# Will this change to a Trainium2 kernel pass its check?

The kernel runs 3 model parts in a row (eva02, sana, gemma270) on the 8 cores of one Trainium2 chip. It is written with Tile and Bass and kept as a source tree under src/, which a build step joins into one file. The check builds it, runs it in the instruction-level simulator with the race detector on, and compares the outputs with a reference. The source before the change passes.

## The change

~~~diff
--- a/src/gemma270/ffn.py
+++ b/src/gemma270/ffn.py
@@ -48,11 +48,11 @@
     m.bank_free(done, 7)
     L.parts_at = m.exchange.spread("parts", L.parts, flat, [done], repeat="R p c -> S p R c")
 def add_parts(m, L):
-    v, dve = m.nc.vector, m.dve
-    dve.wait(L.parts_at)
-    for n in (4, 2):
-        dve.wait(dve.mark(v.tensor_tensor(L.parts[:, 0:n, :], L.parts[:, 0:n, :], L.parts[:, n : 2 * n, :], OP.add)))
-    L.sum_at = dve.mark(v.tensor_tensor(L.fin.rearrange("p k n -> p (k n)"), L.parts[:, 0, :], L.parts[:, 1, :], OP.add))
+    m.pe.wait(L.parts_at)
+    m.bank_wait(3)
+    for r in range(8):
+        inst = m.nc.tensor.matmul(m.psum.bank(3, 80), m.const["eye"], L.parts[:, r, :], start=r == 0, stop=r == 7)
+    L.sum_at = m.pe.mark(inst)
 def residual_rows(m, L):
     t = m.nc.tensor
     m.dve.wait(L.all_at)
@@ -70,9 +70,13 @@
     return m.pe.mark(inst)
 def finish(m, L):
     v, dve = m.nc.vector, m.dve
-    done = rms.square(m, L.sq[:, 0:80], L.fin.rearrange("p k n -> p (k n)"), L.sum_at)
+    total = m.psum.bank(3, 80)
+    m.act.wait(L.sum_at)
+    done = m.act.mark(m.nc.scalar.activation(L.sq[:, 0:80], total, ACT.Square, bias=m.const["zero"][:, 0:1]))
+    dve.wait(done)
     sq = L.sq[:, 0:80].rearrange("p (k n) -> p k n", n=N)
-    gained = dve.mark(v.tensor_tensor(L.fin, L.fin, tables.one_plus(L, 3, N), OP.mult))
+    gained = dve.mark(v.tensor_tensor(L.fin, total.rearrange("p (k n) -> p k n", n=N), tables.one_plus(L, 3, N), OP.mult))
+    m.bank_free(gained, 3)
     r, ready = rms.by_token(m, L, 4, [sq[:, k, :] for k in range(C.KT)], C.D, 2, done)
     m.pe.wait(gained)
     turned = to_rows(m, L.fin, 6)
--- a/src/gemma270/plan.py
+++ b/src/gemma270/plan.py
@@ -38,13 +38,13 @@
         self.h2 = w.put("h2", [128, C.KT, C.TOKENS], BF16)
         self.gelu = w.put("gelu", [128, 2, C.TOKENS], FP32)
         self.hid = w.put("hid", [128, 2, C.TOKENS], BF16)
-        self.part = w.put("part", [128, C.KT, C.TOKENS], FP32)
+        self.part = w.put("part", [128, C.KT, C.TOKENS], BF16)
         self.fin = w.put("fin", [128, C.KT, C.TOKENS], FP32)
         self.xs = w.put("xs", [128, C.KT, C.TOKENS], FP32)
         self.xrow = w.put("xrow", [128, C.D], FP32)
         self.rows = w.put("rows", [128, C.D], BF16)
         self.all = m.exchange.box("g_all", [128, 8, C.KT, 2], FP32)
-        self.parts = m.exchange.box("g_parts", [128, 8, C.KT * C.TOKENS], FP32)
+        self.parts = m.exchange.box("g_parts", [128, 8, C.KT * C.TOKENS], BF16)
 def cols():
     n = lambda x: "gemma270_" + x
     return [(n("g_a"), 5), (n("g_a2"), 5), (n("g_m"), 5), (n("g_m2"), 5), (n("g_qn"), 2), (n("g_kn"), 2), (n("cos"), 1), (n("sin"), 1)]
--- a/src/sana/layer.py
+++ b/src/sana/layer.py
@@ -19,9 +19,8 @@
     ffn.clear_old(m, L)
     project.project(m, L)
     back = beside_norm()
-    warm.keep(m, 1, 3)
     project.close(m, L)
-    warm.keep(m, 1, 2, L.m2.joined)
+    warm.keep(m, 3, 3, L.m2.joined)
     project.turned(m, L, cols)
     back()
     m.stream.hold("s_down1", L.peer_at)
--- a/src/schedule.py
+++ b/src/schedule.py
@@ -80,17 +80,18 @@
             turn_keys((3, 4), (6, 7), m.act, m.act)()
         sana.to_state(m, S, scols, rows, beside_norm, lambda: gemma_tables.build(m, G, gcols))
     with m.section("sana_from_state"):
-        sana.from_state(m, S, scols, rows, lambda: turn_keys([5], [7], m.act))
+        sana.from_state(m, S, scols, rows, lambda: turn_keys((5, 6, 7), (7, 1, 2), m.dve, m.dve, m.dve))
         m.stream.issue()
-        turn_keys((6, 7, 8, 9), (3, 7, 4, 5), m.act, m.dve, m.act, m.dve)()
+        last_keys = turn_keys((8, 9), (6, 7), m.act, m.act)
     with tc.manual_schedule(engines={mybir.EngineType.SP}):
-        last_layer(m, E, S, G, outs, there, y0_all, y1_all)
-def last_layer(m, E, S, G, outs, there, y0_all, y1_all):
+        last_layer(m, E, S, G, outs, there, y0_all, y1_all, last_keys)
+def last_layer(m, E, S, G, outs, there, y0_all, y1_all, last_keys):
     nc, wait = m.nc, m.exchange
     with m.section("y0_there"):
         wait.await_at_first(there[0], y0_all)
     store(nc, m.pid, outs[0], y0_all, E.y)
     with m.section("gemma270_scores"):
+        last_keys()
         m.preload("Exp")
         there.append(wait.to_first("y1", y1_all, S.y, S.y_at))
         gemma.to_scores(m, G, S.y_at)
~~~

## Review

The diff moves the sum of L.parts in add_parts from the vector engine to matmuls into bank 3, with parts now BF16. This look reads src/gemma270/ffn.py around both hunks: who writes L.part, who frees bank 3 before add_parts, and what follows in finish?

~~~text
$ cat -n src/gemma270/ffn.py | sed -n '1,80p'
1	from concourse import mybir
2	from src.gemma270 import config as C, rms, tables
3	OP = mybir.AluOpType
4	ACT = mybir.ActivationFunctionType
5	N = C.TOKENS
6	ROW_BANKS = ((0, 0, 512), (1, 512, 640))
7	def norm(m, L):
8	    v, dve = m.nc.vector, m.dve
9	    sq = L.sq[:, 0:80].rearrange("p (k b r) -> p r k b", k=C.KT, b=2)
10	    done = rms.square(m, sq, L.all, L.all_at)
11	    r, ready = rms.rstd(m, L, 3, [L.sq[:, N * k : N * k + N] for k in range(C.KT)], C.D, 4, done)
12	    tmp = L.tmp[:, 0:80].rearrange("p (k n) -> p k n", n=N)
13	    dst = tmp.rearrange("p k (b r) -> p k r b", b=2)
14	    src = L.all.rearrange("p r k b -> p k r b")
15	    for k in range(C.KT):
16	        gained = dve.mark(v.tensor_scalar(dst[:, k, :, :], src[:, k, :, :], L.one_plus[:, 10 + k : 11 + k], None, OP.mult))
17	    dve.wait(gained, ready)
18	    L.h2_at = dve.mark(v.tensor_tensor(L.h2, tmp, r.unsqueeze(1).to_broadcast([128, 5, N]), OP.mult))
19	    m.bank_free(L.h2_at, 5)
20	def gate_up(m, L):
21	    t = m.nc.tensor
22	    m.pe.wait(L.h2_at)
23	    marks = []
24	    for bank, w in ((0, m.stream.use("g_vg", 1)), (6, m.stream.use("g_up"))):
25	        m.bank_wait(bank)
26	        for j in range(2):
27	            for k in range(C.KT):
28	                inst = t.matmul(m.psum.bank(bank)[:, j * N : (j + 1) * N], w[:, k, j * 128 : (j + 1) * 128], L.h2[:, k, :], start=k == 0, stop=k == C.KT - 1)
29	        marks.append(m.pe.mark(inst))
30	    flat = L.gelu.rearrange("p j n -> p (j n)")
31	    m.act.wait(marks[0])
32	    done = m.act.mark(m.nc.scalar.activation(flat, m.psum.bank(0, 2 * N), ACT.Gelu_apprx_tanh, bias=m.const["zero"][:, 0:1]))
33	    m.bank_free(done, 0)
34	    m.dve.wait(done, marks[1])
35	    L.hid_at = m.dve.mark(m.nc.vector.tensor_tensor(L.hid.rearrange("p j n -> p (j n)"), flat, m.psum.bank(6, 2 * N), OP.mult))
36	    m.bank_free(L.hid_at, 6)
37	def down(m, L):
38	    t, v, dve = m.nc.tensor, m.nc.vector, m.dve
39	    w = m.stream.use("g_o1d", 1)
40	    m.pe.wait(L.hid_at)
41	    m.bank_wait(7)
42	    for j in range(C.KT):
43	        for k in range(2):
44	            inst = t.matmul(m.psum.bank(7)[:, j * N : (j + 1) * N], w[:, k, j * 128 : (j + 1) * 128], L.hid[:, k, :], start=k == 0, stop=k == 1)
45	    dve.wait(m.pe.mark(inst))
46	    flat = L.part.rearrange("p k n -> p (k n)")
47	    done = dve.mark(v.tensor_copy(flat, m.psum.bank(7, 80)))
48	    m.bank_free(done, 7)
49	    L.parts_at = m.exchange.spread("parts", L.parts, flat, [done], repeat="R p c -> S p R c")
50	def add_parts(m, L):
51	    v, dve = m.nc.vector, m.dve
52	    dve.wait(L.parts_at)
53	    for n in (4, 2):
54	        dve.wait(dve.mark(v.tensor_tensor(L.parts[:, 0:n, :], L.parts[:, 0:n, :], L.parts[:, n : 2 * n, :], OP.add)))
55	    L.sum_at = dve.mark(v.tensor_tensor(L.fin.rearrange("p k n -> p (k n)"), L.parts[:, 0, :], L.parts[:, 1, :], OP.add))
56	def residual_rows(m, L):
57	    t = m.nc.tensor
58	    m.dve.wait(L.all_at)
59	    dst = L.xs.rearrange("p k (b r) -> p k r b", b=2)
60	    m.pe.wait(m.dve.mark(m.nc.vector.tensor_copy(dst, L.all.rearrange("p r k b -> p k r b"))))
61	    m.act.wait(to_rows(m, L.xs, 4))
62	    for bank, a, b in ROW_BANKS:
63	        L.xrow_at = m.act.mark(m.nc.scalar.copy(L.xrow[0:N, a:b], m.psum.bank(4 + bank)[0:N, 0 : b - a]))
64	        m.bank_free(L.xrow_at, 4 + bank)
65	def to_rows(m, x, base):
66	    for bank, a, b in ROW_BANKS:
67	        m.bank_wait(base + bank)
68	        for k in range(a // 128, b // 128):
69	            inst = m.nc.tensor.transpose(m.psum.bank(base + bank)[0:N, k * 128 - a : k * 128 - a + 128], x[:, k, :], m.const["eye32"])
70	    return m.pe.mark(inst)
71	def finish(m, L):
72	    v, dve = m.nc.vector, m.dve
73	    done = rms.square(m, L.sq[:, 0:80], L.fin.rearrange("p k n -> p (k n)"), L.sum_at)
74	    sq = L.sq[:, 0:80].rearrange("p (k n) -> p k n", n=N)
75	    gained = dve.mark(v.tensor_tensor(L.fin, L.fin, tables.one_plus(L, 3, N), OP.mult))
76	    r, ready = rms.by_token(m, L, 4, [sq[:, k, :] for k in range(C.KT)], C.D, 2, done)
77	    m.pe.wait(gained)
78	    turned = to_rows(m, L.fin, 6)
79	    dve.wait(ready, turned, L.xrow_at)
80	    for bank, a, b in ROW_BANKS:
~~~

The vector tensor_copy on line 47 writes L.part and line 48 frees bank 7; these lines did not show who frees bank 3 before add_parts. Hazards: bank 3 shared or waiting, square's lost ordering, eye's dtype, BF16 rounding, moved arena bytes, key banks in schedule, dropped warm.keep. From rms.square and rms.rstd on lines 10 to 11 and 73 to 76: which banks and waits do they use?

~~~text
$ cat -n src/gemma270/rms.py | sed -n '1,50p'
1	from concourse import mybir
2	from src.gemma270 import config as C
3	OP = mybir.AluOpType
4	def square(m, out, x, after):
5	    m.dve.wait(after)
6	    return m.dve.mark(m.nc.vector.tensor_tensor(out, x, x, OP.mult))
7	def by_token(m, L, slot, pieces, width, bank, after, eps=C.EPS):
8	    t, v = m.nc.tensor, m.nc.vector
9	    pieces = [p if isinstance(p, tuple) else (p, m.const["ones32"]) for p in pieces]
10	    n = pieces[0][0].shape[1]
11	    m.pe.wait(after, m.const["ones_at"])
12	    m.bank_wait(bank)
13	    for i, (piece, column) in enumerate(pieces):
14	        inst = t.matmul(m.psum.bank(bank)[0:n, 0:1], piece, column[:, 0:1], start=i == 0, stop=i == len(pieces) - 1)
15	    m.dve.wait(m.pe.mark(inst))
16	    r = L.rstd[0:n, slot : slot + 1]
17	    mean = m.dve.mark(v.tensor_scalar(r, m.psum.bank(bank)[0:n, 0:1], 1.0 / width, eps, OP.mult, OP.add))
18	    m.bank_free(mean, bank)
19	    m.pool.wait(mean)
20	    return r, m.pool.mark(m.nc.gpsimd.tensor_tensor(r, r, m.const["minus_half"][0:n, 0:1], OP.pow))
21	def diagonal(m, L, slot, r, ready):
22	    n = r.shape[0]
23	    m.dve.wait(ready)
24	    return m.dve.mark(m.nc.vector.tensor_scalar(L.diag[0:n, slot, 0:n], m.const["eye32"][0:n, 0:n], r, None, OP.mult))
25	def to_all(m, L, slot, n, bank, ready):
26	    m.pe.wait(ready)
27	    m.bank_wait(bank)
28	    out = m.psum.bank(bank, n)
29	    return out, m.pe.mark(m.nc.tensor.matmul(out, m.const["ones32"][0:n, :], L.diag[0:n, slot, 0:n], start=True, stop=True))
30	def rstd(m, L, slot, pieces, width, bank, after, eps=C.EPS):
31	    r, ready = by_token(m, L, slot, pieces, width, bank, after, eps)
32	    return to_all(m, L, slot, r.shape[0], bank + 1, diagonal(m, L, slot, r, ready))
~~~

The rms lines show square waiting and running on the vector engine, and by_token calling bank_wait and bank_free on the bank it takes, which is 2 in finish. From m.bank_wait and m.bank_free on those lines and in the diff: what do they record in src/common/machine.py, the probable home, and how do waits on marks work?

~~~text
$ cat -n src/common/machine.py | sed -n '1,80p'
1	from contextlib import contextmanager
2	from concourse import mybir
3	from src.common import arena
4	class Lane:
5	    def __init__(self, tc, engine, name):
6	        self.e = engine
7	        self.sem = tc.alloc_semaphore(f"{name}_count")
8	        self.n, self.seen, self.section = 0, {}, None
9	    def enter(self, section):
10	        self.n, self.section = 0, section
11	        self.seen = {k: v for k, v in self.seen.items() if k[1] is None}
12	    def mark(self, inst):
13	        inst.then_inc(self.sem, 1)
14	        self.n += 1
15	        return (self.sem, self.n, self.section)
16	    @property
17	    def so_far(self):
18	        return (self.sem, self.n, self.section)
19	    def wait(self, *marks):
20	        for m in marks:
21	            if isinstance(m, list):
22	                self.wait(*m)
23	            elif m is not None and m[2] in (None, self.section):
24	                sem, value, section = m
25	                key = (id(sem), section)
26	                if self.seen.get(key, 0) < value:
27	                    self.e.wait_ge(sem, value)
28	                    self.seen[key] = value
29	class Batch:
30	    def __init__(self, tc, name):
31	        self.sem = tc.alloc_semaphore(name)
32	        self.n = 0
33	    def add(self, lane, out, in_):
34	        lane.e.dma_start(out=out, in_=in_).then_inc(self.sem, 16)
35	        self.n += 16
36	    @property
37	    def all(self):
38	        return (self.sem, self.n, None)
39	class Machine:
40	    def __init__(self, tc, ins):
41	        nc = tc.nc
42	        self.tc, self.nc, self.ins = tc, nc, ins
43	        self.pe = Lane(tc, nc.tensor, "pe")
44	        self.act = Lane(tc, nc.scalar, "act")
45	        self.dve = Lane(tc, nc.vector, "dve")
46	        self.pool = Lane(tc, nc.gpsimd, "pool")
47	        self.sp = Lane(tc, nc.sync, "sp")
48	        self.lanes = (self.pe, self.act, self.dve, self.pool, self.sp)
49	        self.sbuf = arena.Sbuf(nc)
50	        self.psum = arena.Psum(nc)
51	        self.const = {}
52	        self.stream = None
53	        self.exchange = None
54	    @contextmanager
55	    def section(self, name):
56	        done = {}
57	        for lane in self.lanes:
58	            lane.enter(name)
59	        self.psum.free = [None] * 8
60	        before = {i.name for i in self.nc.all_instructions()}
61	        with self.tc.tile_critical(name=name, done=done):
62	            self.also, self.named = {}, []
63	            yield self
64	            body = [i for i in self.nc.all_instructions() if i.name not in before]
65	            mine = [*self.sbuf.touched(body), self.psum.t[:], *self.named]
66	            for lane in self.lanes[:4]:
67	                if lane.n:
68	                    done[(lane.sem, lane.n)] = mine
69	            for (sem, value, _), tensors in self.also.items():
70	                done[(sem, value)] = tensors
71	    def preload(self, function):
72	        self.nc.scalar.preload_act_table(getattr(mybir.ActivationFunctionType, function))
73	    def bank_wait(self, bank):
74	        self.pe.wait(self.psum.free[bank])
75	    def bank_free(self, mark, *banks):
76	        for b in banks:
77	            self.psum.free[b] = mark
~~~

Lines 16 to 28 and 59 showed marks of another section being skipped and bank marks being reset on entering a section, so the last_keys closure, run in gemma270_scores, loses waits from sana_from_state unless the section boundary orders them. From turn_keys in the schedule hunk: what does src/schedule.py do around it, and in which section does each half run?

~~~text
$ cat -n src/schedule.py | sed -n '38,117p'
38	    rows = consts.Rows(m, shelf, 2496)
39	    strided = consts.Strided(m, shelf, "eva02_g_a", "eva02_b_a")
40	    with m.section("eva02"):
41	        consts.load(m, m.act)
42	        tokens.load_all(m, E, lambda: strided.load(m.sp))
43	        consts.build(m)
44	        for x in (cols, scols, gcols):
45	            x.clear()
46	        cols.load(m.sp)
47	        eva02.begin(m, E)
48	        eva02.fill(m, E)
49	        rows.clear()
50	        eva02.projections(m, E, cols, strided)
51	        hello = m.exchange.hello(E.arm_at["k", 1])
52	        attend.run(m, E)
53	        m.preload("Silu")
54	        small = [lambda: rows.load(m.sp, ROWS), lambda: scols.load(m.sp), lambda: gcols.load(m.sp), lambda: tokens.load_own(m, E)]
55	        for load, upto in zip(small, ("e_gate0", "e_up0", "e_gate1", "e_up1")):
56	            m.stream.issue(upto=upto)
57	            load()
58	        m.stream.issue(upto="e_up2")
59	        load_cache(m, G, "k", E.early_free)
60	        load_cache(m, G, "v", [], [0])
61	        m.sp.wait(hello)
62	        def turn_keys(groups, banks, *lanes):
63	            back = [cache.turn_keys(m, G, n, bank) for n, bank in zip(groups, banks)]
64	            return lambda: [write(lane) for write, lane in zip(back, lanes)]
65	        project.trade(m, E, rows, lambda: turn_keys((0, 1), (2, 3), m.dve, m.act)())
66	        scols.turn(4)
67	        gcols.turn(5)
68	        m.sp.wait(E.recv_at)
69	        m.stream.issue(upto="e_down3")
70	        with_half = lambda half, mark: norm_in.moments(m, S, half, mark)
71	        at_end = lambda: (sana_qkv.begin(m, rows, ("k", 0), ("k", 1)), warm.keep(m, 6, 3))
72	        eva02.rest(m, E, cols, rows, with_half, lambda: turn_keys([2], [7], m.act), at_end)
73	        load_cache(m, G, "v", [E.own_free], [1])
74	        m.stream.issue(upto="s_up0")
75	    with m.section("sana_to_state"):
76	        m.preload("Gelu_apprx_tanh")
77	        there = []
78	        def beside_norm():
79	            there.append(m.exchange.to_first("y0", y0_all, E.y, E.y_at))
80	            turn_keys((3, 4), (6, 7), m.act, m.act)()
81	        sana.to_state(m, S, scols, rows, beside_norm, lambda: gemma_tables.build(m, G, gcols))
82	    with m.section("sana_from_state"):
83	        sana.from_state(m, S, scols, rows, lambda: turn_keys([5], [7], m.act))
84	        m.stream.issue()
85	        turn_keys((6, 7, 8, 9), (3, 7, 4, 5), m.act, m.dve, m.act, m.dve)()
86	    with tc.manual_schedule(engines={mybir.EngineType.SP}):
87	        last_layer(m, E, S, G, outs, there, y0_all, y1_all)
88	def last_layer(m, E, S, G, outs, there, y0_all, y1_all):
89	    nc, wait = m.nc, m.exchange
90	    with m.section("y0_there"):
91	        wait.await_at_first(there[0], y0_all)
92	    store(nc, m.pid, outs[0], y0_all, E.y)
93	    with m.section("gemma270_scores"):
94	        m.preload("Exp")
95	        there.append(wait.to_first("y1", y1_all, S.y, S.y_at))
96	        gemma.to_scores(m, G, S.y_at)
97	    with m.section("y1_there"):
98	        wait.await_at_first(there[1], y1_all)
99	    store(nc, m.pid, outs[1], y1_all, S.y, 0, 80)
100	    with m.section("gemma270_values"):
101	        gemma.from_scores(m, G)
102	    with m.section("gemma270_rest"):
103	        m.preload("Gelu_apprx_tanh")
104	        gemma.rest(m, G)
105	        wait.settle()
106	    with m.section("tokens_there"):
107	        wait.pass_after(G.all_at, y1_all)
108	    store(nc, m.pid, outs[1], y1_all, S.y, 80, 128)
109	    nc.sync.dma_start(out=outs[2][:, :], in_=G.rows[0:16, :])
~~~

Lines 62 to 64 and 82 to 96 showed turn_keys calling cache.turn_keys at once and each write in the returned closure; with the change the first half stays in sana_from_state and the writes come in gemma270_scores after y0_there. From the name turn in cache.turn_keys: does src/common/turn.py, likely its helper, mark, wait and free the bank?

~~~text
$ cat -n src/common/turn.py | sed -n '1,45p'
1	from concourse import mybir
2	OP = mybir.AluOpType
3	ACT = mybir.ActivationFunctionType
4	def blocks(m, bank, sources, after=()):
5	    m.pe.wait(m.const["eye_at"], *after)
6	    m.bank_wait(bank)
7	    out = m.psum.half_words(bank)
8	    for i, src in enumerate(sources):
9	        n = src.shape[1]
10	        inst = m.nc.tensor.transpose(out[0:n, i * 128 : i * 128 + src.shape[0]], src, m.const["eye"][0 : src.shape[0], 0 : src.shape[0]])
11	    return m.pe.mark(inst)
12	def out_scaled(m, lane, bank, pieces, after):
13	    lane.wait(after)
14	    marks = []
15	    for at, dst, scale, bias, *rows in pieces:
16	        src = m.psum.half_words(bank)[rows[0] if rows else slice(0, 128), at : at + dst.shape[1]]
17	        if lane is m.act:
18	            inst = m.nc.scalar.activation(dst, src, ACT.Identity, bias=bias, scale=scale)
19	        else:
20	            inst = m.nc.vector.tensor_scalar(dst, src, scale, bias, OP.mult, OP.add)
21	        marks.append(lane.mark(inst))
22	    m.bank_free(marks[-1], bank)
23	    return marks
24	def out_plain(m, lane, dst, src, bank, after):
25	    lane.wait(after)
26	    inst = m.nc.scalar.copy(dst, src) if lane is m.act else m.nc.vector.tensor_copy(dst, src)
27	    mark = lane.mark(inst)
28	    m.bank_free(mark, bank)
29	    return mark
30	def normalized(m, moments, x, z, out, pieces, scale, bias, again=()):
31	    marks, done = {}, []
32	    for ks, _, _ in pieces:
33	        cols = slice(ks[0] * 128, ks[-1] * 128 + 128)
34	        done.append(moments.rows(z[:, cols], x[:, cols]))
35	    for (ks, bank, lane), ready in zip(pieces, done):
36	        turned = blocks(m, bank, [z[:, k * 128 : (k + 1) * 128] for k in ks], [ready])
37	        places = [(i, k) for i, k in enumerate(ks)] + [(ks.index(b), k) for b, k in again if b in ks]
38	        got = out_scaled(m, lane, bank, [(i * 128, out[:, k, :], scale(k), bias(k)) for i, k in places], turned)
39	        marks |= {k: mark for (_, k), mark in zip(places, got)}
40	    return [marks[k] for k in sorted(marks)]
~~~

The closure handling in src/schedule.py was shown, while the definition of cache.turn_keys was not. From turn_keys, warm.keep, eye and the bank numbers in the diff: where are cache.turn_keys, warm.keep, the eye constants, box and spread defined, and which lines use joined?

~~~text
$ grep -rnE 'def (turn_keys|keep|box|spread|to_scores|turned|close|project|put|touched)\b|"eye"|"eye32"|joined|turn\.|beside_norm|sum_at|parts_at|add_parts' src
src/sana/mix.py:33:        turned = turn.blocks(m, bank, [L.mix[:, k * 128 : (k + 1) * 128] for k in range(a, b)], [mark])
src/sana/mix.py:35:        L.mixT_at += [turn.out_plain(m, lane, L.mixT[:, a:b, :], src, bank, turned)] * (b - a)
src/sana/norm_in.py:9:def turned(m, L, cols):
src/sana/norm_in.py:13:    L.hT_at = turn.normalized(
src/sana/layer.py:3:def to_state(m, L, cols, rows, beside_norm, beside_state):
src/sana/layer.py:6:    beside_norm()
src/sana/layer.py:16:def from_state(m, L, cols, rows, beside_norm):
src/sana/layer.py:21:    back = beside_norm()
src/sana/layer.py:24:    warm.keep(m, 1, 2, L.m2.joined)
src/sana/project.py:11:        y = [(lo - a, m.const["eye"], L.y0[:, lo % C.Y_WIDTH : lo % C.Y_WIDTH + hi - lo]) for lo, hi in spans]
src/sana/project.py:13:def project(m, L):
src/sana/project.py:23:def close(m, L):
src/sana/project.py:25:def turned(m, L, cols):
src/sana/project.py:29:    L.h2T_at = turn.normalized(m, L.m2, L.x1, L.z, L.hT, pieces, lambda k: cols.col("sana_g_m", k), lambda k: cols.col("sana_b_m", k))
src/schedule.py:62:        def turn_keys(groups, banks, *lanes):
src/schedule.py:78:        def beside_norm():
src/schedule.py:81:        sana.to_state(m, S, scols, rows, beside_norm, lambda: gemma_tables.build(m, G, gcols))
src/common/turn.py:10:        inst = m.nc.tensor.transpose(out[0:n, i * 128 : i * 128 + src.shape[0]], src, m.const["eye"][0 : src.shape[0], 0 : src.shape[0]])
src/common/norm.py:19:    def close(self, eps):
src/common/norm.py:22:        self.joined = m.dve.mark(v.bn_aggr(self.mv, self.stats.rearrange("p a b -> p (a b)")))
src/common/norm.py:23:        self.ready = rsqrt(m, self.rstd, self.mv[:, 1:2], eps, self.joined)
src/common/warm.py:1:def keep(m, bank, count, *after):
src/common/arena.py:34:    def touched(self, instructions):
src/common/arena.py:41:    def put(self, name, shape, dtype):
src/common/consts.py:15:    c["eye32"] = c["raw"][:, 0:128]
src/common/consts.py:17:    c["eye"], c["swap"] = c["pair"][:, 0:128], c["pair"][:, 128:256]
src/common/consts.py:89:        done = m.pe.mark(m.nc.tensor.transpose(out, self.raw[0 : self.total, :], m.const["eye"][0 : self.total, 0 : self.total]))
src/common/dense.py:19:def turned(m, bank, lhs, rhs, tiles, ks, ready=lambda k: None):
src/common/exchange.py:19:    def box(self, name, shape, dtype):
src/common/exchange.py:28:    def spread(self, name, out, in_, after, **pattern):
src/common/pair.py:14:    out = [m.nc.tensor.matmul(m.psum.bank(base + i, b - a), m.const["eye"], box[:, a:b], start=False, stop=True, skip_group_check=True) for i, (a, b) in enumerate(spans)]
src/gemma270/layer.py:2:def to_scores(m, L, y1_at):
src/gemma270/layer.py:19:    ffn.add_parts(m, L)
src/gemma270/project.py:5:def project(m, L):
src/gemma270/rms.py:24:    return m.dve.mark(m.nc.vector.tensor_scalar(L.diag[0:n, slot, 0:n], m.const["eye32"][0:n, 0:n], r, None, OP.mult))
src/gemma270/ffn.py:49:    L.parts_at = m.exchange.spread("parts", L.parts, flat, [done], repeat="R p c -> S p R c")
src/gemma270/ffn.py:50:def add_parts(m, L):
src/gemma270/ffn.py:52:    dve.wait(L.parts_at)
src/gemma270/ffn.py:55:    L.sum_at = dve.mark(v.tensor_tensor(L.fin.rearrange("p k n -> p (k n)"), L.parts[:, 0, :], L.parts[:, 1, :], OP.add))
src/gemma270/ffn.py:69:            inst = m.nc.tensor.transpose(m.psum.bank(base + bank)[0:N, k * 128 - a : k * 128 - a + 128], x[:, k, :], m.const["eye32"])
(72 lines in all)
~~~

The turn.py lines showed blocks waiting for the bank and returning a mark, and out_plain freeing the bank; the grep showed no definition of cache.turn_keys. From turn_keys at src/schedule.py:63 and bank 3 in add_parts: where in src/gemma270 is turn_keys written, and which lines name 3 or call rms.rstd, rms.to_all, rms.by_token or warm helpers?

~~~text
$ grep -rnE '\b3\b|turn\.|turn_keys|half_words|BANKS|warm\.|rms\.(rstd|to_all|by_token)|keyT|ffn\.|return lambda|out_plain' src/gemma270
src/gemma270/layer.py:15:    ffn.norm(m, L)
src/gemma270/layer.py:16:    ffn.gate_up(m, L)
src/gemma270/layer.py:17:    ffn.down(m, L)
src/gemma270/layer.py:18:    ffn.residual_rows(m, L)
src/gemma270/layer.py:19:    ffn.add_parts(m, L)
src/gemma270/layer.py:20:    ffn.finish(m, L)
src/gemma270/project.py:18:    r, ready = rms.rstd(m, L, 2, [sq[:, k, :] for k in range(C.KT)], C.D, 3, done)
src/gemma270/plan.py:58:        Load("g_o1d", [(0, [128, 3, 640], ktiles(w["o"], 0, 640, (640, 1024))), (1920, [128, 2, 640], ktiles(w["down"], 0, 640))]),
src/gemma270/ffn.py:6:ROW_BANKS = ((0, 0, 512), (1, 512, 640))
src/gemma270/ffn.py:11:    r, ready = rms.rstd(m, L, 3, [L.sq[:, N * k : N * k + N] for k in range(C.KT)], C.D, 4, done)
src/gemma270/ffn.py:62:    for bank, a, b in ROW_BANKS:
src/gemma270/ffn.py:66:    for bank, a, b in ROW_BANKS:
src/gemma270/ffn.py:75:    gained = dve.mark(v.tensor_tensor(L.fin, L.fin, tables.one_plus(L, 3, N), OP.mult))
src/gemma270/ffn.py:76:    r, ready = rms.by_token(m, L, 4, [sq[:, k, :] for k in range(C.KT)], C.D, 2, done)
src/gemma270/ffn.py:80:    for bank, a, b in ROW_BANKS:
src/gemma270/cache.py:4:def turn_keys(m, L, group, bank):
src/gemma270/cache.py:7:    done = turn.blocks(m, bank, sources, [L.kv_at["k", b]])
src/gemma270/cache.py:8:    src = m.psum.half_words(bank, len(sources) * 128)
src/gemma270/cache.py:11:        L.keys_at = getattr(L, "keys_at", []) + [turn.out_plain(m, lane, dst, src, bank, done)]
src/gemma270/attend.py:24:    m.bank_wait(3)
src/gemma270/attend.py:25:    turned = m.psum.half_words(3)[0:8, 0:128]
src/gemma270/attend.py:28:    m.bank_free(done, 3)
src/gemma270/qkv.py:9:    ps = m.psum.half_words(0, 640).rearrange("p (k t) -> p k t", t=128)
src/gemma270/qkv.py:19:    tiles = [(views[0], i) for i in range(5)] + [(views[1], i) for i in range(3)] + [(views[2], i) for i in range(2)] + [(views[3], i) for i in range(2)]
src/gemma270/qkv.py:21:    m.bank_wait(3)
src/gemma270/qkv.py:24:            inst = t.matmul(m.psum.bank(3)[:, 2 * j : 2 * j + 2], w[:, k, i * 128 : (i + 1) * 128], L.h[:, k, :], start=k == 0, stop=k == C.KT - 1)
src/gemma270/qkv.py:35:    L.qkv_at = dve.mark(v.tensor_copy(L.qkv, m.psum.bank(3, 24).rearrange("p (j b) -> p j b", b=2)))
src/gemma270/qkv.py:38:    m.bank_free(L.qkv_at, 3)
src/gemma270/qkv.py:41:    r, ready = rms.rstd(m, L, 1, pieces, C.HEAD, 4, done, C.EPS * C.EPS)
src/gemma270/qkv.py:42:    cos = L.rot[:, 0, :, :].unsqueeze(3).to_broadcast([128, 5, 2, 2])
src/gemma270/qkv.py:58:    r, ready = rms.by_token(m, L, 0, [L.xsq[:, k, 0:2] for k in range(C.KT)], C.D, 1, L.xsq_at)
src/gemma270/qkv.py:61:    L.r, ready = rms.to_all(m, L, 0, 2, 2, L.r_diagonal)
~~~

The grep put turn_keys at src/gemma270/cache.py:4 with each write appended to L.keys_at on line 11; bank 3 is used in qkv.py and attend.py, and project.py:18 takes it through rms.rstd, freed by by_token. From attend.py:24 and keys_at: does the score code wait for the late key writes, and do banks 6 and 7 wait?

~~~text
$ cat -n src/gemma270/attend.py | sed -n '1,60p'
1	from concourse import mybir
2	from src.gemma270 import config as C
3	OP = mybir.AluOpType
4	ACT = mybir.ActivationFunctionType
5	T = C.TILES
6	def scores(m, L):
7	    t = m.nc.tensor
8	    m.pe.wait(L.q_at, *L.keys_at)
9	    m.bank_wait(6)
10	    for b in range(C.SEQS):
11	        for tile in range(T + 1):
12	            at = (b * (T + 1) + tile) * 4
13	            for f in range(2):
14	                keys = L.k[:, b, tile, f, :] if tile < T else L.k16[:, f, b : b + 1].to_broadcast([128, 128])
15	                inst = t.matmul(m.psum.bank(6)[:, at : at + 4], keys, L.q16[:, b, f, :], start=f == 0, stop=f == 1)
16	    L.s_at = m.pe.mark(inst)
17	def softmax(m, L):
18	    t, v, dve = m.nc.tensor, m.nc.vector, m.dve
19	    all_scores = m.psum.bank(6, 2 * (T + 1) * 4).rearrange("p (b t h) -> p b t h", t=T + 1, h=4)
20	    dve.wait(L.s_at)
21	    peak = L.peak.rearrange("p (b h) -> p b h", h=4)
22	    done = dve.mark(v.tensor_reduce(peak, all_scores.rearrange("p b t h -> p b h t"), mybir.AxisListType.X, OP.max))
23	    m.pe.wait(done)
24	    m.bank_wait(3)
25	    turned = m.psum.half_words(3)[0:8, 0:128]
26	    dve.wait(m.pe.mark(t.transpose(turned, L.peak, m.const["eye"])))
27	    done = dve.mark(v.tensor_reduce(L.top[0:8, 0:1], turned, mybir.AxisListType.X, OP.max))
28	    m.bank_free(done, 3)
29	    dve.wait(done)
30	    m.pe.wait(dve.mark(v.tensor_scalar(L.diag16[0:8, :], m.const["eye"][0:8, 0:8], L.top[0:8, 0:1], None, OP.mult)))
31	    m.bank_wait(7)
32	    dve.wait(m.pe.mark(t.matmul(m.psum.bank(7, 8), m.const["ones"][0:8, :], L.diag16[0:8, :], start=True, stop=True)))
33	    done = dve.mark(v.tensor_copy(L.sums, m.psum.bank(7, 8)))
34	    m.bank_free(done, 7)
35	    dve.wait(done)
36	    top = L.sums.rearrange("p (b h) -> p b h", h=4).unsqueeze(2).to_broadcast([128, 2, T + 1, 4])
37	    done = dve.mark(v.tensor_tensor(L.s, all_scores, top, OP.subtract))
38	    m.bank_free(done, 6)
39	    m.act.wait(done)
40	    flat = "p b t h -> p (b t h)"
41	    L.p_at = m.act.mark(m.nc.scalar.activation(L.p.rearrange(flat), L.s.rearrange(flat), ACT.Exp, bias=m.const["zero"][:, 0:1], scale=C.SCORE_SCALE))
42	def values(m, L):
43	    t, v, dve = m.nc.tensor, m.nc.vector, m.dve
44	    m.pe.wait(L.p_at, L.kv_at["v", 0], L.kv_at["v", 1])
45	    m.bank_wait(0)
46	    sums = m.psum.bank(0, 8 * T).rearrange("p (b t h) -> p b t h", t=T, h=4)
47	    for b in range(2):
48	        inst = t.matmul(sums[:, b, :, :], m.const["ones"], L.p[:, b, 0:T, :], start=True, stop=True)
49	    summed = m.pe.mark(inst)
50	    m.bank_wait(1)
51	    for b in range(2):
52	        for f in range(2):
53	            at = (b * 2 + f) * 4
54	            for tile in range(T):
55	                inst = t.matmul(m.psum.bank(1)[:, at : at + 4], L.v[:, b, tile, f, :], L.p[:, b, tile, :], start=tile == 0, stop=tile == T - 1)
56	    mixed = m.pe.mark(inst)
57	    dve.wait(summed)
58	    total = L.top.rearrange("p (b h) -> p b h", h=4)
59	    done = dve.mark(v.tensor_reduce(total, sums.rearrange("p b t h -> p b h t"), mybir.AxisListType.X, OP.add))
60	    m.bank_free(done, 0)
~~~

Line 8 waits for L.keys_at, so scores follow the late key writes; lines 9 and 31 call bank_wait on banks 6 and 7. From the schedule and sana hunks, where banks 7, 1 and 2 hold keys and the remaining warm.keep uses bank 3: which lines of src/sana take, wait for or free banks, and when does back run?

~~~text
$ grep -rnE 'bank|psum|warm\.|back|beside|pair\.|dense\.|blocks|pieces =|^def (from_state|project|close|turned|rest)|\(\[|\(\(|(ffn|project|mix|out)\.[a-z_]+\(m' src/sana
src/sana/mix.py:18:        m.bank_wait(j)
src/sana/mix.py:22:            inst[j] = t.matmul(m.psum.bank(j)[:, at], L.qT[rows, g, :], L.state[rows, at], start=True, stop=True)
src/sana/mix.py:24:    sums = m.psum.banks(0, 4)[:, :, 0 : C.STATE].rearrange("p j (g e) -> p j g e", e=C.WITH_SUM)
src/sana/mix.py:30:    for bank, lane, a, b in ((4, m.act, 0, 4), (5, m.dve, 4, 9)):
src/sana/mix.py:31:        over = L.den[:, :, a:b].unsqueeze(3).to_broadcast([128, 4, b - a, C.HEAD])
src/sana/mix.py:33:        turned = turn.blocks(m, bank, [L.mix[:, k * 128 : (k + 1) * 128] for k in range(a, b)], [mark])
src/sana/mix.py:34:        src = m.psum.half_words(bank, (b - a) * 128).rearrange("p (k t) -> p k t", t=128)
src/sana/mix.py:35:        L.mixT_at += [turn.out_plain(m, lane, L.mixT[:, a:b, :], src, bank, turned)] * (b - a)
src/sana/mix.py:36:    m.bank_free(mark, 0, 1, 2, 3)
src/sana/config.py:6:SPANS = tuple((c * CHUNK, (c + 1) * CHUNK) for c in range(CHUNKS))
src/sana/norm_in.py:9:def turned(m, L, cols):
src/sana/norm_in.py:12:    pieces = [((0, 1, 2, 3), 4, m.act), ((4, 5, 6, 7), 5, m.dve)]
src/sana/layer.py:3:def to_state(m, L, cols, rows, beside_norm, beside_state):
src/sana/layer.py:6:    beside_norm()
src/sana/layer.py:7:    warm.keep(m, 5, 4)
src/sana/layer.py:13:    mix.total(m, L, mix.trade(m, L))
src/sana/layer.py:15:    beside_state()
src/sana/layer.py:16:def from_state(m, L, cols, rows, beside_norm):
src/sana/layer.py:17:    project.begin(m, L, rows, 0, 1)
src/sana/layer.py:18:    mix.shares(m, L, lambda: project.begin(m, L, rows, 2))
src/sana/layer.py:19:    ffn.clear_old(m, L)
src/sana/layer.py:20:    project.project(m, L)
src/sana/layer.py:21:    back = beside_norm()
src/sana/layer.py:22:    warm.keep(m, 1, 3)
src/sana/layer.py:23:    project.close(m, L)
src/sana/layer.py:24:    warm.keep(m, 1, 2, L.m2.joined)
src/sana/layer.py:25:    project.turned(m, L, cols)
src/sana/layer.py:26:    back()
src/sana/layer.py:28:    ffn.up(m, L, cols)
src/sana/layer.py:29:    part_at = pair.send_sums(m, "s_part", L.part_peer, L.sent, C.SPANS, ffn.down(m, L, rows, 1, 4), 4)
src/sana/layer.py:30:    ffn.down(m, L, rows, 0, 0)
src/sana/layer.py:31:    L.y_at = pair.finish(m, L.x1, L.y, C.SPANS, pair.add_peer(m, L.part_peer, part_at, C.SPANS, 0), 0)
src/sana/project.py:10:        spans = [(lo, hi) for lo, hi in ((a, min(b, C.Y_WIDTH)), (C.Y_WIDTH, b)) if lo < hi]
src/sana/project.py:12:        dense.begin(m, BANKS[c], C.CHUNK, rows.row("sana_b_o", a, b), *y)
src/sana/project.py:13:def project(m, L):
src/sana/project.py:15:    for c, bank in enumerate(BANKS):
src/sana/project.py:18:        done = dense.group(m, bank, C.CHUNK, lambda k: L.mixT[:, k, :], lambda k: w[:, k, :], range(C.KT), None, lambda k: L.mixT_at[k], first=False)
src/sana/project.py:20:        m.act.wait(L.m2.piece(c, m.psum.bank(bank, C.CHUNK), done))
src/sana/project.py:21:        L.x1_at.append(m.act.mark(m.nc.scalar.copy(L.x1[:, a:b], m.psum.bank(bank, C.CHUNK))))
src/sana/project.py:22:        m.bank_free(L.x1_at[-1], bank)
(62 lines in all)
~~~

The grep showed back run on layer.py:26, after project.turned, so the key writes out of banks 7, 1 and 2 are issued, and those banks freed by them, there; mix.py:36 frees banks 0 to 3 on one mark. The pieces of project.turned and the value of BANKS were not shown. From layer.py:21 to 26: does src/sana/project.py reuse 7, 1 or 2 before back?

~~~text
$ cat -n src/sana/project.py | sed -n '1,32p'
1	from concourse import mybir
2	from src.common import dense, turn
3	from src.common.norm import Moments
4	from src.sana import config as C
5	OP = mybir.AluOpType
6	BANKS = (6, 7, 0)
7	def begin(m, L, rows, *chunks):
8	    for c in chunks:
9	        a, b = c * C.CHUNK, (c + 1) * C.CHUNK
10	        spans = [(lo, hi) for lo, hi in ((a, min(b, C.Y_WIDTH)), (C.Y_WIDTH, b)) if lo < hi]
11	        y = [(lo - a, m.const["eye"], L.y0[:, lo % C.Y_WIDTH : lo % C.Y_WIDTH + hi - lo]) for lo, hi in spans]
12	        dense.begin(m, BANKS[c], C.CHUNK, rows.row("sana_b_o", a, b), *y)
13	def project(m, L):
14	    L.m2, L.x1_at = Moments(m, L.shelf, "s_m2", C.CHUNKS), []
15	    for c, bank in enumerate(BANKS):
16	        w = m.stream.use(f"s_o{c}")
17	        a, b = c * C.CHUNK, (c + 1) * C.CHUNK
18	        done = dense.group(m, bank, C.CHUNK, lambda k: L.mixT[:, k, :], lambda k: w[:, k, :], range(C.KT), None, lambda k: L.mixT_at[k], first=False)
19	        m.stream.done(f"s_o{c}", done)
20	        m.act.wait(L.m2.piece(c, m.psum.bank(bank, C.CHUNK), done))
21	        L.x1_at.append(m.act.mark(m.nc.scalar.copy(L.x1[:, a:b], m.psum.bank(bank, C.CHUNK))))
22	        m.bank_free(L.x1_at[-1], bank)
23	def close(m, L):
24	    L.m2.close(C.EPS)
25	def turned(m, L, cols):
26	    m.act.wait(cols.ready)
27	    m.dve.wait(cols.ready, *L.x1_at)
28	    pieces = [((0, 1, 2), 4, m.act), ((3, 4, 5), 5, m.dve), ((6, 7, 8), 6, m.act)]
29	    L.h2T_at = turn.normalized(m, L.m2, L.x1, L.z, L.hT, pieces, lambda k: cols.col("sana_g_m", k), lambda k: cols.col("sana_b_m", k))
30	    L.peer_at = m.exchange.to_peer("s_hT", L.hT_peer, L.hT, [L.h2T_at[5], L.h2T_at[8]])
~~~

Line 28 of project.py gives the turned pieces banks 4, 5 and 6, so 7, 1 and 2 are not reused before back. Left are bank 6 for the last keys after down and send_sums, called at layer.py:29, and ffn.up after back. From those calls: where do ffn, dense, pair and warm wait for and free their banks?

~~~text
$ grep -rnE 'bank_(wait|free)|^def (begin|group|turned|send_sums|add_peer|finish|up|down|keep|clear_old)|dense\.|[^_]BANKS|bank, lane' src
src/sana/mix.py:18:        m.bank_wait(j)
src/sana/mix.py:30:    for bank, lane, a, b in ((4, m.act, 0, 4), (5, m.dve, 4, 9)):
src/sana/mix.py:36:    m.bank_free(mark, 0, 1, 2, 3)
src/sana/norm_in.py:9:def turned(m, L, cols):
src/sana/project.py:7:def begin(m, L, rows, *chunks):
src/sana/project.py:12:        dense.begin(m, BANKS[c], C.CHUNK, rows.row("sana_b_o", a, b), *y)
src/sana/project.py:15:    for c, bank in enumerate(BANKS):
src/sana/project.py:18:        done = dense.group(m, bank, C.CHUNK, lambda k: L.mixT[:, k, :], lambda k: w[:, k, :], range(C.KT), None, lambda k: L.mixT_at[k], first=False)
src/sana/project.py:22:        m.bank_free(L.x1_at[-1], bank)
src/sana/project.py:25:def turned(m, L, cols):
src/sana/ffn.py:5:def clear_old(m, L):
src/sana/ffn.py:8:def up(m, L, cols):
src/sana/ffn.py:18:            done = dense.turned(m, bank, lambda k, t: w[:, k, t], lambda k: tokens[:, k, :], tiles, range(C.KT), ready)
src/sana/ffn.py:28:            m.bank_free(L.hidT_at[g][k], bank)
src/sana/ffn.py:29:def down(m, L, rows, g, base):
src/sana/ffn.py:36:        marks.append(dense.group(m, base + c, C.CHUNK, lambda k: L.hidT[:, g, k, :], rhs, range(C.HID_KT), bias, lambda k: L.hidT_at[g][k], last=g == 1))
src/sana/qkv.py:10:def begin(m, rows, *which):
src/sana/qkv.py:12:        dense.begin(m, BANKS[n] + c, C.CHUNK, term(rows, n, c))
src/sana/qkv.py:16:    done = dense.group(m, BANKS[n] + c, C.CHUNK, lambda k: L.hT[:, k, :], lambda k: w[:, k, :], range(C.KT), bias, lambda k: L.hT_at[k], first=bias is not None)
src/sana/qkv.py:23:        m.bank_free(mark, c)
src/sana/qkv.py:31:        m.bank_free(mark, 3 + c)
src/sana/qkv.py:35:    m.bank_wait(6)
src/sana/qkv.py:42:    m.bank_free(L.part_at, 6)
src/sana/qkv.py:47:        done = dense.turned(m, c, lambda k, t: w[:, k, t * 128 : (t + 1) * 128], lambda k: L.hT[:, k, :], range(3), range(C.KT))
src/sana/qkv.py:53:        m.bank_free(mark, c)
src/common/turn.py:6:    m.bank_wait(bank)
src/common/turn.py:22:    m.bank_free(marks[-1], bank)
src/common/turn.py:28:    m.bank_free(mark, bank)
src/common/turn.py:35:    for (ks, bank, lane), ready in zip(pieces, done):
src/common/warm.py:1:def keep(m, bank, count, *after):
src/common/warm.py:3:    m.bank_wait(bank)
src/common/warm.py:6:    m.bank_free(m.pe.mark(inst), bank)
src/common/machine.py:73:    def bank_wait(self, bank):
src/common/machine.py:75:    def bank_free(self, mark, *banks):
src/common/consts.py:87:        m.bank_wait(bank)
src/common/consts.py:92:        m.bank_free(self.ready, bank)
src/common/dense.py:1:def group(m, bank, cols, lhs, rhs, tiles, bias=None, ready=lambda k: None, first=True, last=True):
src/common/dense.py:5:        m.bank_wait(bank)
src/common/dense.py:13:def begin(m, bank, cols, *terms):
src/common/dense.py:14:    m.bank_wait(bank)
(136 lines in all)
~~~

The grep showed warm.py:3 and 6 waiting for and freeing its bank, dense.py:5 and 14 waiting and sana/ffn.py:28 freeing; pair's frees for bank 6 were not shown and stay open. Last, from L.parts and m.exchange.spread at ffn.py:49 and exchange.py:19 and 28: how are box memory, counts and the settling of arrivals done once the vector engine no longer waits for parts_at?

~~~text
$ cat -n src/common/exchange.py | sed -n '1,80p'
1	from concourse.replica_groups import get_cc_xor_peer_info, get_hbm_peer
2	from src.common.arena import FP32, WIDTH
3	ARMS, CORES = 128, 8
4	ENGINES = 8
5	def route_to_first(logical):
6	    peer = get_cc_xor_peer_info(logical, logical % CORES)
7	    mask, kept = peer.peer_dma_mask, 0
8	    for bit in range(16):
9	        if mask >> bit & 1 and kept.bit_count() < ENGINES:
10	            kept |= 1 << bit
11	    assert kept.bit_count() == ENGINES
12	    return peer.peer_pid, peer.peer_routing_id, kept
13	class Exchange:
14	    PAIR_ENGINES = 16
15	    def __init__(self, m):
16	        self.m = m
17	        self.at = 0
18	        self.sent = {}
19	    def box(self, name, shape, dtype):
20	        n = WIDTH[dtype]
21	        for d in shape[1:]:
22	            n *= d
23	        t = self.m.sbuf.place(name, shape, dtype, "mail", self.at)
24	        self.at += -(-n // 32) * 32
25	        return t
26	    def semaphores(self, name):
27	        return self.m.tc.alloc_semaphore(f"{name}_there"), self.m.tc.alloc_semaphore(f"{name}_here")
28	    def spread(self, name, out, in_, after, **pattern):
29	        m = self.m
30	        there, here = self.semaphores(name)
31	        m.pool.wait(*after)
32	        m.nc.gpsimd.remote_dma_broadcast_einops(out, in_, remote_sem=there, local_sem=here, **pattern)
33	        self.sent[name] = (here, m.nc.gpsimd.remote_dma_broadcast_local_sem_inc, None)
34	        return (there, 16, None)
35	    def hello(self, after):
36	        out = self.box("hello", [128, 8, 2], FP32)
37	        return self.spread("hello", out, self.m.const["zero"][:, 0:2], [after], repeat="R p c -> S p R c")
38	    def to_peer(self, name, out, in_, after):
39	        m, g = self.m, self.m.nc.gpsimd
40	        there, here = self.semaphores(name)
41	        m.pool.wait(*after)
42	        for arm in g.switch_core_id(n=ARMS):
43	            peer = get_hbm_peer(arm.pa)
44	            assert peer.peer_dma_mask.bit_count() == self.PAIR_ENGINES
45	            g.remote_dma(out, in_, there, here, peer.peer_pid, peer.peer_routing_id, peer.peer_dma_mask)
46	        self.sent[name] = (here, self.PAIR_ENGINES, None)
47	        return (there, self.PAIR_ENGINES, None)
48	    def to_first(self, name, whole, in_, after):
49	        m, g = self.m, self.m.nc.gpsimd
50	        there, here = self.semaphores(name)
51	        m.pool.wait(*after)
52	        for arm in g.switch_core_id(n=ARMS):
53	            rank = arm.logical % CORES
54	            if rank:
55	                g.remote_dma(whole[rank * 128 : (rank + 1) * 128, :], in_, there, here, *route_to_first(arm.logical))
56	            else:
57	                g.sem_inc(here, ENGINES)
58	        self.sent[name] = (here, ENGINES, None)
59	        m.named.append(whole)
60	        return there
61	    def await_at_first(self, there, whole):
62	        m, s = self.m, self.m.nc.sync
63	        total = (CORES - 1) * ENGINES
64	        s.wait_ge(there, (m.pid == 0) * total)
65	        s.clobber_nop([s.lower_ap(whole)])
66	        m.also[m.sp.mark(s.nop())] = [whole]
67	    def pass_after(self, mark, whole):
68	        m, s = self.m, self.m.nc.sync
69	        m.sp.wait(mark)
70	        s.keepalive_nop([s.lower_ap(whole)])
71	        m.also[m.sp.mark(s.nop())] = [whole]
72	    def settle(self, *arrivals):
73	        self.m.pool.wait(*self.sent.values(), *arrivals)
~~~

exchange.py:19 to 34 showed boxes placed one after another at 32-byte steps by dtype width, and spread returning a wait of 16 whatever the size; settle on line 73 waits on pool alone. Open: pair's free of bank 6, the boundary ordering inside tile_critical, the arena behind w.put and the tolerance for BF16 parts. How does the changed kernel run?

## Verdict

1. The change sums parts by eight matmuls into bank 3, sends parts as BF16, drops one warm.keep and moves the other to bank 3, puts key groups 5 to 7 into banks 7, 1, 2 and delays the writes of groups 8 and 9.
2. Bank 3: rms.rstd at gemma270/project.py:18 takes it, and rms.py:18 frees it after the mean. add_parts calls bank_wait(3); the activation follows sum_at, and the vector multiply follows the activation before bank_free.
3. Arrival: the tensor engine now waits on parts_at, count 16 (exchange.py:34), and residual_rows stands ahead of it, so no cycle shows. Boxes step by dtype width (exchange.py:20 to 24).
4. Keys 5 to 7: project.turned uses banks 4, 5, 6 (project.py:28) and warm.keep bank 3, so 7, 1, 2 stay untouched until back. mix.py:36 frees 1 and 2; project.py:22 frees 7.
5. Keys 8 and 9: machine.py:23 skips their foreign marks. Lines 65 to 68 name psum and touched tensors in done, which likely orders the section. attend.py:8 waits for keys_at; lines 9 and 31 call bank_wait on banks 6 and 7.
6. Open: pair's free of bank 6 after send_sums, w.put's arena, the boundary's internals, and BF16 rounding, which weighs most. h2 and hid are BF16 already, so the rounding likely stays within tolerance.

Forecast: passes.

## The check

~~~text
tile_stack_eva02_sana_gemma270.py: 43 modules, 2028 lines
Relative error of output 0 in the simulator: 4.547e-03
Relative error of output 1 in the simulator: 4.138e-03
Relative error of output 2 in the simulator: 5.483e-03
1 passed
~~~

## What the pass rests on

The run passed, with relative errors of 4.547e-03, 4.138e-03 and 5.483e-03, so the BF16 parts stayed within tolerance; the order of the last two engines on bank 3 was not separately shown. From finish in the diff: does the safety of bank 3 rest on the scalar engine's wait for sum_at, or does another order already cover its read?

In finish, m.act.wait(L.sum_at) orders the Square activation on the scalar engine after the eight matmuls that accumulate the parts in bank 3. The vector multiply reads the same bank and waits on done, the activation's mark, so it inherits that order. The latest mark of the tensor engine that the scalar engine waits for in residual_rows comes from transposes issued before these matmuls. Without the wait, both reads of bank 3 are likely unordered with the matmul writes, and the race detector should report a data race on PSUM.

~~~diff
--- a/src/gemma270/ffn.py
+++ b/src/gemma270/ffn.py
@@ -71,7 +71,6 @@
 def finish(m, L):
     v, dve = m.nc.vector, m.dve
     total = m.psum.bank(3, 80)
-    m.act.wait(L.sum_at)
     done = m.act.mark(m.nc.scalar.activation(L.sq[:, 0:80], total, ACT.Square, bias=m.const["zero"][:, 0:1]))
     dve.wait(done)
     sq = L.sq[:, 0:80].rearrange("p (k n) -> p k n", n=N)
~~~

Data race: the build should succeed, and the race detector should raise RaceCondition on bank 3 of PSUM, between the matmuls of add_parts and the Square activation of finish or the vector multiply after it.

~~~text
tile_stack_eva02_sana_gemma270.py: 43 modules, 2027 lines
E   concourse.bass_interp.WorkerRaceCondition: Worker process crashed during simulation: 1 (exit code 1), 2 (exit code 1), 3 (exit code 1), 4 (exit code 1), 5 (exit code 1), 6 (exit code 1), 7 (exit code 1), 8 (exit code 1)
E   Worker 1 raised bass_rust.PsumBankConflict: PSUM bank conflict (core 0): Activation READ(banks) and the earlier PE WRITE(banks) both use PSUM bank 3, partitions 0-31, and nothing orders them: the earlier instruction is PE instruction #1895 and engine Activation is only synchronized with PE instructions through #1887. Two engines may not access one 2048-byte PSUM bank within the same 32-partition quadrant at the same time, reads included and whether or not their bytes overlap (here partitions 0-127 on PE and 0-127 on Activation): the bank is one single-ported RAM per partition and the hardware does not arbitrate. On trn2 the NEFF runs to completion and NRT reports TRAINIUM_NC_ERROR_TYPE_PSUM_COLLISION (NRT_EXEC_COMPLETED_WITH_ERR, code 1004), a colliding read can return corrupted data and a colliding Activation or DVE write is mostly dropped; measured for every pairing of a PE write, an Activation read or write and a DVE read or write in one block, clean across quadrants and across banks. Order the two with a semaphore wait, or put them on different banks. (neuron-cc's scheduler f
E   Prior Instruction I-5433 :  PE Matmult out=[dt.float32@banks_set+1536:[[4096, 128], [1, 80]]] in=[dt.bfloat16@timed_kernel/g_parts_195_set+560:[[640, 128], [1, 80]], dt.bfloat16@timed_kernel/c_pair_197_set:[[256, 128], [1, 128]]] start_tensor_calc=False stop_tensor_calc=True tile_size=(128, 128) tile_position=(0, 0)  update:S[pe_count]++1 layer=timed_kernel
E   Current Instruction I-5434 : ACT Activation out=[dt.float32@timed_kernel/g_sq_165_set:[[80, 128], [1, 80]]] in=[dt.float32@banks_set+1536:[[4096, 128], [1, 80]], dt.float32@timed_kernel/c_zero_200_set:[[8, 128], [1, 1]], 1, 0] func=ActivationFunctionType.Square  update:S[act_count]++1 layer=timed_kernel
E   Prior WRITE AP: PhysicalAccessPattern(ap=[[4096, 128], [1, 80]], offset=1536, dtype=dt.float32, dynamic_ap_info=None, memref='banks', memsetref='banks_set', shape_register=None, bass_ap=None)
E   Current READ AP: PhysicalAccessPattern(ap=[[4096, 128], [1, 80]], offset=1536, dtype=dt.float32, dynamic_ap_info=None, memref='banks', memsetref='banks_set', shape_register=None, bass_ap=None)
E   Prior Instruction Traceback:
E     File "test_sim_stack_eva02_sana_gemma270.py", line 1161, in test_tile_stack_eva02_sana_gemma270
E       _rtest()
E     File "test_sim_stack_eva02_sana_gemma270.py", line 867, in test_tile_stack_eva02_sana_gemma270
E       _ret = tile_stack_eva02_sana_gemma270_kernel(tc, ins, outs)
E     File "src/main.py:12, in tile_stack_eva02_sana_gemma270_kernel
E       schedule__program(tc, ins, outs)
E     File "src/schedule.py:87, in schedule__program
E       schedule__last_layer(m, E, S, G, outs, there, y0_all, y1_all, last_keys)
E     File "src/schedule.py:105, in schedule__last_layer
E       gemma270_layer__rest(m, G)
E     File "src/gemma270/layer.py:19, in gemma270_layer__rest
E       gemma270_ffn__add_parts(m, L)
E     File "src/gemma270/ffn.py:54, in gemma270_ffn__add_parts
E       inst = m.nc.tensor.matmul(m.psum.bank(3, 80), m.const["eye"], L.parts[:, r, :], start=r == 0, stop=r == 7)
E   Current Instruction Traceback:
E     File "test_sim_stack_eva02_sana_gemma270.py", line 1161, in test_tile_stack_eva02_sana_gemma270
E       _rtest()
E     File "test_sim_stack_eva02_sana_gemma270.py", line 867, in test_tile_stack_eva02_sana_gemma270
E       _ret = tile_stack_eva02_sana_gemma270_kernel(tc, ins, outs)
E     File "src/main.py:12, in tile_stack_eva02_sana_gemma270_kernel
E       schedule__program(tc, ins, outs)
E     File "src/schedule.py:87, in schedule__program
E       schedule__last_layer(m, E, S, G, outs, there, y0_all, y1_all, last_keys)
E     File "src/schedule.py:105, in schedule__last_layer
E       gemma270_layer__rest(m, G)
E     File "src/gemma270/layer.py:20, in gemma270_layer__rest
E       gemma270_ffn__finish(m, L)
E     File "src/gemma270/ffn.py:74, in gemma270_ffn__finish
E       done = m.act.mark(m.nc.scalar.activation(L.sq[:, 0:80], total, gemma270_ffn__ACT.Square, bias=m.const["zero"][:, 0:1]))
E   (The other workers' errors are in this exception's `raised`, and on stderr.)
1 failed
~~~

## Why

In src/gemma270/ffn.py, add_parts accumulates L.parts into PSUM bank 3 with eight matmuls and marks the last one as L.sum_at. In finish, the scalar engine waits for that mark before its Square activation reads the bank; the vector multiply waits for the activation, and its own mark frees the bank. The changed kernel passed. With only m.act.wait(L.sum_at) removed, worker 1 raised PsumBankConflict on bank 3: the matmul was PE instruction #1895, and Activation was synchronized with PE only through #1887. The runs do not isolate the key banks, the late key writes, the warm.keep changes or the BF16 parts.

The kernel passed, before and after the change, where the engine that squares the sum waited for L.sum_at, and failed where the scalar engine's wait was removed.

Read before the verdict: src/gemma270/ffn.py:1-80, src/gemma270/rms.py:1-50, src/common/machine.py:1-80, src/schedule.py:38-117, src/common/turn.py:1-45, src/gemma270/attend.py:1-60, src/sana/project.py:1-32, src/common/exchange.py:1-80.
